# Will this change to a Trainium2 kernel pass its check?

The kernel runs 4 model parts in a row (deberta, vae, musicgen, opt350) on the 8 cores of one Trainium2 chip. It is written with Tile and Bass and kept as a source tree under src/, which a build step joins into one file. The check builds it, runs it in the instruction-level simulator with the race detector on, and compares the outputs with a reference. The source before the change passes.

## The change

~~~diff
--- a/src/common/norms.py
+++ b/src/common/norms.py
@@ -25,27 +25,27 @@
         if k:
             each(k - 1)
     each(2 * n - 1)
-def few_columns(kit, v, vb, mean, rstd, out, gain, bias, eps, key):
+def few_columns(kit, ps, scratch, out, gain, bias, eps, key):
     nc = kit.nc
-    _, tiles, cols = v.shape
+    vb, c, mean, rstd = scratch
+    _, tiles, cols = ps.shape
     size = tiles * P
     spread = lambda t: t.unsqueeze(1).to_broadcast([P, tiles, cols])
     wide = lambda t: t.unsqueeze(2).to_broadcast([P, tiles, cols])
-    sums = []
-    for i in range(2):
-        if sums:
-            nc.vector.tensor_scalar_mul(mean, sums[0][:], 1.0 / size)
-            nc.vector.tensor_sub(v, v, spread(mean))
-            nc.vector.tensor_mul(vb, v, v)
-        else:
-            nc.vector.tensor_copy(vb, v)
-        sums.append(kit.bank(key, [P, cols], i=i))
+    def add_up(i):
+        total = kit.bank(key, [P, cols], i=i)
         for k in range(tiles):
-            nc.tensor.matmul(sums[-1][:], kit.ones[:], vb[:, k, :], start=k == 0, stop=k == tiles - 1)
-    nc.vector.tensor_mul(v, v, wide(gain))
-    ln_exp(kit, rstd, sums[1][:], 1.0 / size, eps)
-    nc.vector.tensor_mul(v, v, spread(rstd))
-    nc.vector.tensor_add(out, v, wide(bias))
+            nc.tensor.matmul(total[:], kit.ones[:], vb[:, k, :], start=k == 0, stop=k == tiles - 1)
+        return total[:]
+    nc.vector.tensor_copy(vb, ps)
+    nc.vector.tensor_scalar_mul(mean, add_up(0), 1.0 / size)
+    nc.vector.tensor_sub(c, ps, spread(mean))
+    nc.scalar.activation(vb, c, ACT.Square)
+    total = add_up(1)
+    nc.vector.tensor_mul(c, c, wide(gain))
+    ln_exp(kit, rstd, total, 1.0 / size, eps)
+    nc.vector.tensor_mul(c, c, spread(rstd))
+    nc.vector.tensor_add(out, c, wide(bias))
 def ln_exp(kit, out, x, scale, eps):
     a = kit.nc.scalar
     a.activation(out, x, ACT.Ln, bias=kit.eps[:, eps : eps + 1], scale=scale)
--- a/src/common/order.py
+++ b/src/common/order.py
@@ -11,6 +11,8 @@
 def behind(kit, later, earlier, why="hand order"):
     if earlier is not None and not kit.by_hand:
         _dep(kit, later, earlier, mybir.DependencyClass.NoSync, why)
+def no_wait(kit, later, earlier, why):
+    kit.tc.declare_no_dep(_ins(later), _ins(earlier), reason=why)
 @contextmanager
 def by_hand(kit, *engines):
     e = mybir.EngineType
--- a/src/deberta/qkv.py
+++ b/src/deberta/qkv.py
@@ -21,8 +21,11 @@
             for k in range(KT):
                 self.nc.tensor.transpose(ps[:, k, :], self.kit.state["d_xn"][b][:, k:D:KT], self.kit.ident[:])
             copy = self.nc.scalar.copy if b % 2 else self.nc.vector.tensor_copy
-            copy(self.xT[:, :, 128 * b : 128 * b + 128], ps[:])
-            self.nc.vector.tensor_copy(self.xTq[:, :, 64 * b : 64 * b + 64], ps[:, :, ds(self.kit.pid("vector") // 4 * 64, 64)])
+            whole = copy(self.xT[:, :, 128 * b : 128 * b + 128], ps[:])
+            own = ps[:, :, ds(self.kit.pid("vector") // 4 * 64, 64)]
+            part = self.nc.vector.tensor_copy(self.xTq[:, :, 64 * b : 64 * b + 64], own)
+            if b % 2:
+                order.no_wait(self.kit, part, whole, "both read the bank")
             self.turns += 1
     def keys(self, c0, n, w, bias, i):
         ps = self.kit.bank("d.k", [128, n], i=i)
--- a/src/musicgen/ffn.py
+++ b/src/musicgen/ffn.py
@@ -35,7 +35,7 @@
         out = part[:, 4 * half : 4 * half + 4, :].rearrange("p a b -> p (a b)")
         nc.vector.scalar_tensor_tensor(out, x[:, cols], 0.125, ps[:], ALU.mult, ALU.add)
     (st["m_parts"],) = kit.post.scatter("m_part", (part[:], "R p S c -> S p R c"))
-    warm.up(kit, "m.warm", 6, 1)
+    warm.up(kit, "m.warm", 12, 1)
 def finish(kit):
     nc, total = kit.nc, kit.sb("m_sum")
     ps = kit.bank("m.sum", [128, 128])
--- a/src/opt350/attention.py
+++ b/src/opt350/attention.py
@@ -59,24 +59,26 @@
     meanwhile()
     warm.up(kit, "o.warm", 5)
     return mixes
-def layer_norm(kit, i, v, out, gain, bias):
-    scratch = kit.sb("o_ln", copy=i)
-    norms.few_columns(
-        kit, v[:], kit.sb("o_vb", copy=i)[:], scratch[:, 0, :], scratch[:, 1, :], out[:],
-        VECS.span(kit, gain, KT), VECS.span(kit, bias, KT), EPS, "o.ln",
-    )
+def begin(kit, ps, x, row):
+    nc = kit.nc
+    nc.tensor.matmul(ps[:].rearrange("p k c -> p (k c)"), kit.ident[:], x[:].rearrange("p k c -> p (k c)"), start=True, stop=False)
+    for f in range(KT):
+        nc.tensor.matmul(ps[:, f, :], row[0:1, 128 * f : 128 * f + 128], kit.ones[0:1, 0:B], start=False, stop=False)
+def layer_norm(kit, i, ps, out, gain, bias):
+    small = kit.sb("o_ln", copy=i)
+    scratch = (kit.sb("o_vb", copy=i)[:], kit.sb("o_v", copy=i)[:], small[:, 0, :], small[:, 1, :])
+    norms.few_columns(kit, ps[:], scratch, out[:], VECS.span(kit, gain, KT), VECS.span(kit, bias, KT), EPS, "o.ln")
 def run(kit, meanwhile):
     nc, st = kit.nc, kit.state
     queries_and_keys(kit)
     mixes = attend(kit, meanwhile)
-    v, x1 = kit.sb("o_v"), kit.sb("o_x1")
-    nc.vector.tensor_add(v[:], st["o_xT"][:], VECS.span(kit, "b_o", KT).unsqueeze(2).to_broadcast([128, KT, B]))
-    ps = kit.bank("o.wo", [128, KT, B])
+    x1 = st["o_x1"] = kit.sb("o_x1")
+    ps, mms = kit.bank("o.wo", [128, KT, B]), []
+    begin(kit, ps, st["o_xT"], st["o_bo"])
     for f in range(KT):
-        mms = accumulate(nc, ps[:, f, :], ((st["o_wo"][:, k, 128 * f : 128 * f + 128], mixes[:, k, :]) for k in range(KT)))
-        if f == 0:
-            kit.mark("o_mix", mms[0])
-    nc.vector.tensor_add(v[:], v[:], ps[:])
-    layer_norm(kit, 0, v, x1, "g_a", "b_a")
-    st["o_x1"] = x1
+        for k in range(KT):
+            w = st["o_wo"][:, k, 128 * f : 128 * f + 128]
+            mms.append(nc.tensor.matmul(ps[:, f, :], w, mixes[:, k, :], start=False, stop=f == k == KT - 1))
+    kit.mark("o_mix", mms[0])
+    layer_norm(kit, 0, ps, x1, "g_a", "b_a")
 
--- a/src/opt350/ffn.py
+++ b/src/opt350/ffn.py
@@ -1,7 +1,7 @@
 from src.common import warm
 from src.common.kit import BF16
 from src.common.matmul import accumulate
-from src.opt350.attention import layer_norm
+from src.opt350.attention import begin, layer_norm
 from src.opt350.config import B, D, FT, KT
 from src.opt350.plan import VECS
 def run(kit):
@@ -19,15 +19,14 @@
     part = kit.sb("o_part")
     nc.vector.tensor_copy(part[:], ps[:])
     (parts,) = kit.post.gather("o_part", (part[:], "R p k c -> S p R k c"))
-    warm.up(kit, "o.warm", 10, 1)
-    v = kit.sb("o_v", copy=1)
-    base = kit.sb("o_v", copy=0)
-    nc.vector.tensor_add(base[:], x1[:], VECS.span(kit, "b_down", KT).unsqueeze(2).to_broadcast([128, KT, B]))
     ps = kit.bank("o.sum", [128, KT, B])
-    accumulate(nc, ps[:], ((kit.ident[:], parts[:, r]) for r in range(8)))
-    nc.vector.tensor_add(v[:], ps[:], base[:])
+    begin(kit, ps, x1, st["o_bdown"])
+    warm.up(kit, "o.warm", 9, 1)
+    flat = ps[:].rearrange("p k c -> p (k c)")
+    for r in range(8):
+        nc.tensor.matmul(flat, kit.ident[:], parts[:, r].rearrange("p k c -> p (k c)"), start=False, stop=r == 7)
     y3T = kit.sb("o_y3T")
-    layer_norm(kit, 1, v, y3T, "g_m", "b_m")
+    layer_norm(kit, 1, ps, y3T, "g_m", "b_m")
     ps = kit.bank("o.y3", [B, D], BF16)
     for k in range(KT):
         nc.tensor.transpose(ps[:, 128 * k : 128 * k + 128], y3T[:, k, :], kit.ident[:])
--- a/src/opt350/load.py
+++ b/src/opt350/load.py
@@ -12,7 +12,7 @@
     return parts
 VECTORS = [vectors(VECS)]
 EARLY = [Load("o_K", cache_parts("opt350_k_past")), Load("o_V", cache_parts("opt350_v_past"))]
-FIRST = [tiles("o_w" + n, "opt350_w_" + n) for n in ("q", "k", "v")] + [row("o_bv", "opt350_b_v"), tiles("o_wo", "opt350_w_o", 4)]
+FIRST = [tiles("o_w" + n, "opt350_w_" + n) for n in ("q", "k", "v")] + [row("o_bo", "opt350_b_o"), row("o_bdown", "opt350_b_down"), row("o_bv", "opt350_b_v"), tiles("o_wo", "opt350_w_o", 4)]
 LATE = [tiles("o_up", "opt350_w_up"), tiles("o_down", "opt350_w_down")]
 def constants(kit):
     nc = kit.nc
--- a/src/opt350/plan.py
+++ b/src/opt350/plan.py
@@ -3,7 +3,7 @@
 from src.common.vectors import Pack, whole
 from src.opt350.config import B, D, FF, FT, KT
 VECS = Pack("o_vecs", "d_ffn", "end", [whole(k, "opt350_b_" + k, 1) for k in ("q", "k")] + [whole("b_up", "opt350_b_up", FT)] + [
-    whole(k, "opt350_" + k, KT) for k in ("b_o", "g_a", "b_a", "b_down", "g_m", "b_m")])
+    whole(k, "opt350_" + k, KT) for k in ("g_a", "b_a", "g_m", "b_m")])
 BANKS = {
     "o.vecs": (0,), "o.kT": (6, 7, 0), "o.xT": (0,), "o.qkv": (1, 2, 3), "o.s": (4,), "o.pT": (5,), "o.o": (6,), "o.wo": (0,),
     "o.ln": (6, 7), "o.up": (1,), "o.down": (2,), "o.sum": (5,), "o.y3": (3,),
@@ -17,6 +17,8 @@
         Buf("o_up", (KT, FF), BF16, "v_attn", "end"),
         Buf("o_down", (FT, D), BF16, "v_attn", "end"),
         Buf("o_bv", (128,), BF16, "v_c1", "o_qkv"),
+        Buf("o_bo", (D,), BF16, "v_c1", "o_attn"),
+        Buf("o_bdown", (D,), BF16, "v_c1", "end"),
         Buf("o_K", (B, 128), BF16, "d_attn", "m_cross"),
         Buf("o_V", (B, 128), BF16, "d_attn", "o_attn"),
         Buf("o_KT", (B, 129), BF16, "m_self", "o_attn"),
~~~

## Review

The change rewrites few_columns, starts PSUM accumulations early with an identity matmul, adds two bias rows and drops a dependency in qkv.py. Which phases bound the o_ tiles in the opt350 plan, and which banks do they use?

~~~text
$ cat -n src/opt350/plan.py | sed -n '1,70p'
1	from src.common.arena import Buf
2	from src.common.kit import BF16, F32
3	from src.common.vectors import Pack, whole
4	from src.opt350.config import B, D, FF, FT, KT
5	VECS = Pack("o_vecs", "d_ffn", "end", [whole(k, "opt350_b_" + k, 1) for k in ("q", "k")] + [whole("b_up", "opt350_b_up", FT)] + [
6	    whole(k, "opt350_" + k, KT) for k in ("b_o", "g_a", "b_a", "b_down", "g_m", "b_m")])
7	BANKS = {
8	    "o.vecs": (0,), "o.kT": (6, 7, 0), "o.xT": (0,), "o.qkv": (1, 2, 3), "o.s": (4,), "o.pT": (5,), "o.o": (6,), "o.wo": (0,),
9	    "o.ln": (6, 7), "o.up": (1,), "o.down": (2,), "o.sum": (5,), "o.y3": (3,),
10	    "o.warm": (1, 4),
11	}
12	def bufs():
13	    cols = (KT, B)
14	    return VECS.bufs() + [
15	        *(Buf("o_w" + n, (KT, 128), BF16, "v_c1", "o_qkv") for n in ("q", "k", "v")),
16	        Buf("o_wo", (KT, D), BF16, "v_c1", "o_attn"),
17	        Buf("o_up", (KT, FF), BF16, "v_attn", "end"),
18	        Buf("o_down", (FT, D), BF16, "v_attn", "end"),
19	        Buf("o_bv", (128,), BF16, "v_c1", "o_qkv"),
20	        Buf("o_K", (B, 128), BF16, "d_attn", "m_cross"),
21	        Buf("o_V", (B, 128), BF16, "d_attn", "o_attn"),
22	        Buf("o_KT", (B, 129), BF16, "m_self", "o_attn"),
23	        Buf("o_Q", (B, 64), BF16, "d_load", "o_attn"),
24	        Buf("o_vs", (128,), BF16, "d_load", "o_attn"),
25	        Buf("o_diag", (B, 2), BF16, "d_load", "o_attn"),
26	        Buf("o_new", (B, 2), BF16, "o_attn", "o_attn"),
27	        Buf("o_xT", cols, BF16, "o_qkv", "end"),
28	        Buf("o_P", (129,), BF16, "o_attn", "o_attn"),
29	        Buf("o_PT", (64,), BF16, "o_attn", "o_attn"),
30	        Buf("o_st", (4,), F32, "o_attn", "o_attn"),
31	        Buf("o_pn", (1,), F32, "o_attn", "o_attn"),
32	        Buf("o_mixT", (B,), BF16, "o_attn", "o_attn"),
33	        Buf("o_mixes", (8, B), BF16, "m_ffn", "o_attn"),
34	        Buf("o_v", cols, F32, "o_attn", "end", copies=2),
35	        Buf("o_vb", cols, BF16, "o_attn", "end", copies=2),
36	        Buf("o_ln", (2, B), F32, "o_attn", "end", copies=2),
37	        Buf("o_x1", cols, BF16, "o_attn", "end"),
38	        Buf("o_hf", (FT, B), F32, "o_attn", "end"),
39	        Buf("o_hid", (FT, B), BF16, "o_attn", "end"),
40	        Buf("o_part", cols, BF16, "o_attn", "end"),
41	        Buf("o_parts", (8, *cols), BF16, "o_attn", "end"),
42	        Buf("o_y3T", cols, BF16, "end", "end"),
43	        Buf("o_y3", (D,), BF16, "end", "end"),
44	    ]
~~~

Lines 12 to 44 give the phases: o_wo spans v_c1 to o_attn, o_xT is BF16, o_v and o_vb have two copies; o.sum is bank 5, o.wo bank 0, o.warm banks 1 and 4. What does attention.py do before and around the new accumulation?

~~~text
$ cat -n src/opt350/attention.py | sed -n '1,80p'
1	from src.common import norms, softmax, warm
2	from src.common.kit import ALU, BF16, F32
3	from src.common.matmul import accumulate
4	from src.opt350.config import B, EPS, KT, PAST
5	from src.opt350.plan import VECS
6	def take_rows(kit):
7	    nc, rows = kit.nc, kit.state["m_rows"]
8	    ps = kit.bank("o.xT", [128, KT, B])
9	    mms = accumulate(nc, ps[:], ((kit.ident[:], rows[:, r]) for r in range(8)))
10	    kit.mark("o_in", mms[0])
11	    xT = kit.state["o_xT"] = kit.sb("o_xT")
12	    nc.vector.tensor_add(xT[:], ps[:], kit.state["m_xq"][:])
13	def queries_and_keys(kit):
14	    nc, st = kit.nc, kit.state
15	    xT, Q, KTt = (st[n] for n in ("o_xT", "o_Q", "o_KT"))
16	    ps = {}
17	    for i, n in enumerate("qk"):
18	        ps[n] = kit.bank("o.qkv", [128, B], i=i)
19	        accumulate(nc, ps[n][:], ((st["o_w" + n][:, k, :], xT[:, k, :]) for k in range(KT)))
20	    flat = Q[:].rearrange("p b c -> p (b c)")
21	    for h in range(2):
22	        r = slice(64 * h, 64 * h + 64)
23	        out = flat[r, 32 * h : 32 * h + 65 * (B - 1) + 1 : 65]
24	        nc.vector.tensor_scalar(out, ps["q"][r, :], VECS.column(kit, "q")[r, :], 0.125, ALU.add, ALU.mult)
25	    nc.vector.tensor_scalar_add(KTt[:, :, PAST], ps["k"][:], VECS.column(kit, "k"))
26	def values(kit):
27	    nc, st = kit.nc, kit.state
28	    xT, vs = st["o_xT"], st["o_vs"]
29	    ps = kit.bank("o.qkv", [B, 128], i=2)
30	    pairs = [(xT[:, k, :], st["o_wv"][:, k, :]) for k in range(KT)]
31	    accumulate(nc, ps[:], [(kit.ones[0:1, 0:B], st["o_bv"][0:1, :])] + pairs)
32	    nc.scalar.copy(vs[0:B, 0:64], ps[:, 0:64])
33	    nc.scalar.copy(vs[32 : 32 + B, 64:128], ps[:, 64:128])
34	def attend(kit, meanwhile):
35	    nc, st = kit.nc, kit.state
36	    s = kit.bank("o.s", [64, PAST + 1])
37	    accumulate(nc, s[:], ((st["o_Q"][:, b, :], st["o_KT"][:, b, :]) for b in range(B)))
38	    prob, sm = kit.sb("o_P"), kit.sb("o_st")
39	    softmax.peak(kit, s[:], prob[0:64, :], sm)
40	    values(kit)
41	    softmax.divide(kit, prob[0:64, :], sm, nc.vector)
42	    ps = kit.bank("o.pT", [128, 64], BF16)
43	    nc.tensor.transpose(ps[:], prob[0:64, 0:PAST], kit.ident[0:64, 0:64])
44	    pn, new = kit.sb("o_pn"), kit.sb("o_new")
45	    nc.vector.tensor_copy(pn[0:64, :], prob[0:64, PAST : PAST + 1])
46	    nc.vector.tensor_scalar_mul(new[0:64], st["o_diag"][0:64], pn[0:64, :])
47	    PT = kit.sb("o_PT")
48	    nc.vector.tensor_copy(PT[:], ps[:])
49	    o = kit.bank("o.o", [128, B, 2])
50	    nc.tensor.matmul(o[:].rearrange("p b h -> p (b h)"), st["o_vs"][0:64, :], new[0:64].rearrange("p b h -> p (b h)"), start=True, stop=False)
51	    two = PT[:].rearrange("p (h b) -> p b h", h=2)
52	    for b in range(B):
53	        nc.tensor.matmul(o[:, b, :], st["o_V"][:, b, :], two[:, b, :], start=False, stop=b == B - 1)
54	    mixT = kit.sb("o_mixT")
55	    for h in range(2):
56	        r = slice(64 * h, 64 * h + 64)
57	        nc.vector.tensor_copy(mixT[r, :], o[r, :, h])
58	    (mixes,) = kit.post.gather("o_mix", (mixT[:], "R p c -> S p R c"))
59	    meanwhile()
60	    warm.up(kit, "o.warm", 5)
61	    return mixes
62	def layer_norm(kit, i, v, out, gain, bias):
63	    scratch = kit.sb("o_ln", copy=i)
64	    norms.few_columns(
65	        kit, v[:], kit.sb("o_vb", copy=i)[:], scratch[:, 0, :], scratch[:, 1, :], out[:],
66	        VECS.span(kit, gain, KT), VECS.span(kit, bias, KT), EPS, "o.ln",
67	    )
68	def run(kit, meanwhile):
69	    nc, st = kit.nc, kit.state
70	    queries_and_keys(kit)
71	    mixes = attend(kit, meanwhile)
72	    v, x1 = kit.sb("o_v"), kit.sb("o_x1")
73	    nc.vector.tensor_add(v[:], st["o_xT"][:], VECS.span(kit, "b_o", KT).unsqueeze(2).to_broadcast([128, KT, B]))
74	    ps = kit.bank("o.wo", [128, KT, B])
75	    for f in range(KT):
76	        mms = accumulate(nc, ps[:, f, :], ((st["o_wo"][:, k, 128 * f : 128 * f + 128], mixes[:, k, :]) for k in range(KT)))
77	        if f == 0:
78	            kit.mark("o_mix", mms[0])
79	    nc.vector.tensor_add(v[:], v[:], ps[:])
80	    layer_norm(kit, 0, v, x1, "g_a", "b_a")
~~~

Which files of src/ define or use few_columns, the banks, the warm matmuls, the row loads, and the names ones and ident?

~~~text
$ grep -rnE 'few_columns|def bank|def sb|def up\(|def row|def tiles|def mark|\.ones\b|ident *=|def _dep|no_dep|"m_part"|o_mix\b|class Load|EARLY|FIRST|LATE' src
src/opt350/attention.py:31:    accumulate(nc, ps[:], [(kit.ones[0:1, 0:B], st["o_bv"][0:1, :])] + pairs)
src/opt350/attention.py:58:    (mixes,) = kit.post.gather("o_mix", (mixT[:], "R p c -> S p R c"))
src/opt350/attention.py:64:    norms.few_columns(
src/opt350/attention.py:78:            kit.mark("o_mix", mms[0])
src/opt350/load.py:14:EARLY = [Load("o_K", cache_parts("opt350_k_past")), Load("o_V", cache_parts("opt350_v_past"))]
src/opt350/load.py:15:FIRST = [tiles("o_w" + n, "opt350_w_" + n) for n in ("q", "k", "v")] + [row("o_bv", "opt350_b_v"), tiles("o_wo", "opt350_w_o", 4)]
src/opt350/load.py:16:LATE = [tiles("o_up", "opt350_w_up"), tiles("o_down", "opt350_w_down")]
src/deberta/output.py:4:def rows(kit):
src/deberta/attention.py:65:            self.kit.nc.tensor.matmul(self.score[0][:, 0:512], self.kit.ones[:], self.kit.filler[:], start=True, stop=True)
src/deberta/attention.py:120:    def tiles(self):
src/deberta/attention.py:122:        inputs = [st[n] for n in ("d_QT", "d_QT2", "d_KT", "d_T", "d_V", "d_early")] + [self.kit.anti, self.kit.ident, self.kit.ones, self.kit.filler]
src/deberta/ffn.py:40:    def up(self, t, k):
src/deberta/ffn.py:68:    def tiles(self):
src/deberta/load.py:7:def rows_of_x(kit):
src/deberta/load.py:34:FIRST = [Load("d_w" + n, narrow("deberta_w_" + n)) for n in ("k", "q", "v")]
src/deberta/load.py:35:LOADS = FIRST + [Load("d_wo", wo_parts), row("d_bo", "deberta_b_o"), tiles("d_up", "deberta_w_up", 1)]
src/musicgen/plan.py:41:        Buf("m_part", (8, 128), BF16, "m_ffn", "o_attn"),
src/musicgen/attention.py:6:def rows_in(kit):
src/musicgen/ffn.py:30:    part = kit.sb("m_part")
src/musicgen/ffn.py:37:    (st["m_parts"],) = kit.post.scatter("m_part", (part[:], "R p S c -> S p R c"))
src/musicgen/load.py:10:LATE = [tiles("m_wco", "musicgen_w_co", 4)]
src/vae/attention.py:86:    accumulate(nc, ps[:], [(kit.ones[0:1, :], st["v_bo"][0:1, :])] + pairs)
src/vae/load.py:32:EARLY = [Load("v_c1", conv_parts("vae_w_c1")), Load("v_c2", conv_parts("vae_w_c2"))]
src/schedule.py:21:    ("m_part", [Land("m_parts")]),
src/schedule.py:22:    ("o_mix", [Land("o_mixes")]),
src/schedule.py:37:        loads = d_load.LOADS + v_load.EARLY + o_load.EARLY + v_load.LOADS + m_load.LOADS + o_load.VECTORS + o_load.FIRST + m_load.LATE + o_load.LATE
src/schedule.py:53:            v_layer.store(kit, kit.marks["o_mix"])
src/common/warm.py:2:def up(kit, key, n, i=0):
src/common/warm.py:5:        kit.nc.tensor.matmul(ps[:], kit.ones[:], kit.filler[:], start=True, stop=True)
src/common/kit.py:19:    def sb(self, name, **kw):
src/common/kit.py:21:    def bank(self, key, shape, dtype=F32, i=0):
src/common/kit.py:23:    def mark(self, name, inst):
src/common/arena.py:49:    def sb(self, name, copy=0, shape=None, dtype=None):
src/common/arena.py:56:    def bank(self, key, i, shape, dtype):
src/common/stream.py:2:class Load:
src/common/stream.py:5:def tiles(buf, name, k=None):
src/common/stream.py:11:def row(buf, name):
src/common/order.py:5:def _dep(kit, later, earlier, kind, why):
src/common/consts.py:19:    kit.ident, kit.anti, kit.ones, kit.ident32, kit.filler, kit.eps = (kit.sb(n) for n in names)
src/common/consts.py:21:    nc.vector.memset(kit.ones[:], 1.0)
(46 lines in all)
~~~

Lines 14 to 33 of attention.py and the grep show one caller of few_columns, and values using kit.ones with o_bv. Hazards: arena room and neighbours for o_bo and o_bdown, load queue counts, early use of banks 0 and 5, the declared no-dependency. How does schedule.py order loads and phases?

~~~text
$ cat -n src/schedule.py | sed -n '1,80p'
1	from src.common import arena, consts, norms, order, stream
2	from src.common.exchange import Land, Post
3	from src.deberta import config as d_config, layer as d_layer, load as d_load, output as d_output, plan as d_plan
4	from src.musicgen import config as m_config, ffn as m_ffn, layer as m_layer, load as m_load, plan as m_plan
5	from src.opt350 import attention as o_attention, config as o_config, ffn as o_ffn, load as o_load, plan as o_plan
6	from src.vae import config as v_config, conv as v_conv, layer as v_layer, load as v_load, plan as v_plan
7	STAGES = [
8	    "d_load", "d_qkv", "d_attn", "d_mix", "d_ffn", "d_out", "v_c1", "v_c2", "v_qkv", "v_attn", "v_out",
9	    "m_self", "m_cross", "m_ffn", "o_qkv", "o_attn", "end",
10	]
11	MEETINGS = [
12	    ("d_mix", [Land("d_recv")]),
13	    *((f"v_gn{i}", [Land("v_all", i, (8, 4, 4))]) for i in (0, 1)),
14	    ("v_gn2", [Land("v_all", 2, (8, 4, 2)), Land("v_xs")]),
15	    ("y0", ()),
16	    ("m_odd", [Land("m_odd", rows=64)]),
17	    ("m_mix0", [Land("m_mixes", 0)]),
18	    ("m_mix1", [Land("m_mixes", 1)]),
19	    ("y1", ()),
20	    ("m_rows", [Land("m_rows")]),
21	    ("m_part", [Land("m_parts")]),
22	    ("o_mix", [Land("o_mixes")]),
23	    ("m_sum", [Land("m_y2")]),
24	    ("o_part", [Land("o_parts")]),
25	]
26	def shard_spec():
27	    return {**d_config.SHARDS, **v_config.SHARDS, **m_config.SHARDS, **o_config.SHARDS}
28	def run(kit):
29	    bufs = consts.bufs(STAGES[0], STAGES[-1]) + d_plan.bufs() + v_plan.bufs() + m_plan.bufs() + o_plan.bufs()
30	    table = arena.plan(bufs, STAGES)
31	    banks = {**d_plan.BANKS, **v_plan.BANKS, **m_plan.BANKS, **o_plan.BANKS}
32	    sb_pool, ps_pool = arena.pools(kit.tc)
33	    with sb_pool as sb, ps_pool as ps:
34	        kit.arena = arena.Arena(kit.tc, sb, ps, table, banks)
35	        consts.build(kit)
36	        norms.table(kit)
37	        loads = d_load.LOADS + v_load.EARLY + o_load.EARLY + v_load.LOADS + m_load.LOADS + o_load.VECTORS + o_load.FIRST + m_load.LATE + o_load.LATE
38	        kit.stream = stream.Stream(kit, loads)
39	        d_layer.start(kit)
40	        constants(kit)
41	        with order.by_hand(kit):
42	            kit.post = Post(kit, MEETINGS)
43	            d_layer.run(kit, lambda k: v_conv.take(kit, k))
44	            v_plan.VECS.turn(kit, "v.vecs")
45	            v_layer.run(kit, lambda: while_second_norm(kit), [("o_bv", "v_gn0"), ("o_wo", "v_gn1")])
46	            d_output.send(kit, kit.marks["v_s"])
47	            m_layer.hand_over(kit, lambda: m_load.memory(kit))
48	            fills = [while_self_gathers, after_self, while_cross_gathers, after_cross]
49	            m_layer.run(kit, [lambda f=f: f(kit) for f in fills])
50	            o_attention.take_rows(kit)
51	            d_output.store(kit, kit.marks["o_in"])
52	            o_attention.run(kit, lambda: m_ffn.finish(kit))
53	            v_layer.store(kit, kit.marks["o_mix"])
54	            o_ffn.run(kit)
55	def constants(kit):
56	    v_load.constants(kit)
57	    m_load.constants(kit)
58	    o_load.constants(kit)
59	def while_second_norm(kit):
60	    d_output.rows(kit)
61	    m_plan.VECS.turn(kit, "m.vecs")
62	def while_self_gathers(kit):
63	    kit.stream.issue("m_wco", gate=kit.marks["m_in"])
64	    o_load.turn_keys(kit)
65	def after_self(kit):
66	    kit.stream.issue("o_down", gate=kit.marks["m_mix0"])
67	def while_cross_gathers(kit):
68	    o_plan.VECS.turn(kit, "o.vecs")
69	def after_cross(kit):
70	    v_layer.send(kit, kit.marks["m_mix1"])
~~~

The previous lines named schedule.py line 37 as the place that joins the load lists and arena.py lines 49 and 56 as the placement calls. How does arena.py place the buffers by phase, and does it guard reuse of bytes and banks?

~~~text
$ cat -n src/common/arena.py | sed -n '1,80p'
1	from dataclasses import dataclass
2	from concourse import mybir
3	import concourse.bass as bass
4	from src.common.kit import P
5	LIMIT = 207 * 1024
6	ALIGN = 64
7	BANK = 2048
8	@dataclass
9	class Buf:
10	    name: str
11	    shape: tuple
12	    dtype: object
13	    first: str
14	    last: str
15	    copies: int = 1
16	    offset: int = -1
17	    def bytes(self):
18	        n = mybir.dt.size(self.dtype)
19	        for d in self.shape:
20	            n *= d
21	        return -(-n // ALIGN) * ALIGN
22	def _first_fit(bufs, at):
23	    placed, offsets = [], {}
24	    for b in bufs:
25	        lo, hi, need = at[b.first], at[b.last], b.bytes() * b.copies
26	        assert lo <= hi, b.name
27	        busy = sorted((offsets[o.name], offsets[o.name] + o.bytes() * o.copies) for o in placed if at[o.first] <= hi and at[o.last] >= lo)
28	        off = 0
29	        for s, e in busy:
30	            if off + need <= s:
31	                break
32	            off = max(off, e)
33	        offsets[b.name] = off
34	        placed.append(b)
35	    return max(offsets[b.name] + b.bytes() * b.copies for b in bufs), offsets
36	def plan(bufs, stages):
37	    at = {s: i for i, s in enumerate(stages)}
38	    size, span = (lambda b: b.bytes() * b.copies), (lambda b: at[b.last] - at[b.first])
39	    keys = [lambda b: (-size(b), at[b.first]), lambda b: (-span(b), -size(b)), lambda b: -size(b) * (1 + span(b)), lambda b: (at[b.first], -size(b))]
40	    top, offsets = min((_first_fit(sorted(bufs, key=k), at) for k in keys), key=lambda r: r[0])
41	    assert top <= LIMIT, f"SBUF plan needs {top} bytes of {LIMIT}"
42	    for b in bufs:
43	        b.offset = offsets[b.name]
44	    return {b.name: b for b in bufs}
45	class Arena:
46	    def __init__(self, tc, sb_pool, ps_pool, table, banks):
47	        self.tc, self.sb_pool, self.ps_pool, self.table, self.banks = tc, sb_pool, ps_pool, table, banks
48	        self.count = 0
49	    def sb(self, name, copy=0, shape=None, dtype=None):
50	        b = self.table[name]
51	        assert copy < b.copies
52	        self.count += 1
53	        return self.sb_pool.tile(
54	            [P, *(shape or b.shape)], dtype or b.dtype, name=f"{name}_{self.count}", offset=b.offset + copy * b.bytes()
55	        )
56	    def bank(self, key, i, shape, dtype):
57	        self.count += 1
58	        return self.ps_pool.tile(list(shape), dtype, name=f"{key}_{self.count}", offset=self.banks[key][i] * BANK)
59	def pools(tc):
60	    return (
61	        tc.tile_pool(name="sb", bufs=1),
62	        tc.tile_pool(name="ps", bufs=1, space=bass.MemoryType.PSUM),
63	    )
~~~

The previous grep placed _dep at order.py line 5 and the mark and bank helpers in kit.py. Which instructions of qkv.py does the declare_no_dep concern?

~~~text
$ cat -n src/deberta/qkv.py | sed -n '1,75p'
1	from src.common import order, warm
2	from src.common.kit import ALU, BF16, ds
3	from src.common.matmul import accumulate
4	from src.deberta import biases
5	from src.deberta.config import D, KB, KT
6	class Projections:
7	    def __init__(self, kit):
8	        self.kit, self.nc, st = kit, kit.nc, kit.state
9	        self.wq, self.wk, self.wv = st["d_wq"], st["d_wk"], st["d_wv"]
10	        self.xT, self.xTq, self.QT, self.QT2, self.KT, self.V = (kit.sb("d_" + n) for n in ("xT", "xTq", "QT", "QT2", "KT", "V"))
11	        st.update(d_QT=self.QT, d_QT2=self.QT2, d_KT=self.KT, d_V=self.V)
12	        self.turns = 0
13	    def pairs_of_heads(self):
14	        self.wk10, self.wq22 = (self.kit.sb("d_w2", copy=i) for i in range(2))
15	        for at, src in ((0, 64), (64, 0)):
16	            self.nc.vector.tensor_copy(self.wk10[:, :, at : at + 64], self.wk[:, :, src : src + 64])
17	            self.nc.vector.tensor_copy(self.wq22[:, :, at : at + 64], self.wq[:, :, 128:192])
18	    def turn(self, blocks):
19	        for b in blocks:
20	            ps = self.kit.bank("d.xT", [128, KT, 128], BF16, self.turns % 3)
21	            for k in range(KT):
22	                self.nc.tensor.transpose(ps[:, k, :], self.kit.state["d_xn"][b][:, k:D:KT], self.kit.ident[:])
23	            copy = self.nc.scalar.copy if b % 2 else self.nc.vector.tensor_copy
24	            copy(self.xT[:, :, 128 * b : 128 * b + 128], ps[:])
25	            self.nc.vector.tensor_copy(self.xTq[:, :, 64 * b : 64 * b + 64], ps[:, :, ds(self.kit.pid("vector") // 4 * 64, 64)])
26	            self.turns += 1
27	    def keys(self, c0, n, w, bias, i):
28	        ps = self.kit.bank("d.k", [128, n], i=i)
29	        accumulate(self.nc, ps[:], ((w[:, k, 0:128], self.xT[:, k, c0 : c0 + n]) for k in range(KT)))
30	        self.nc.scalar.add(self.KT[:, 0, c0 : c0 + n], ps[:], biases.column(self.kit, bias))
31	    def keys_third(self):
32	        w = self.wk[:, :, 128:192]
33	        ps = [self.kit.bank("d.k", [128, 512], i=i) for i in range(2)]
34	        for k in range(KT):
35	            for i in range(2):
36	                out = ps[i][64 * i : 64 * i + 64, :]
37	                self.nc.tensor.matmul(out, w[:, k, :], self.xT[:, k, 512 * i : 512 * i + 512], start=k == 0, stop=k == KT - 1)
38	        bias = biases.column(self.kit, "k2")
39	        for i in range(2):
40	            rows = slice(64 * i, 64 * i + 64)
41	            self.nc.scalar.add(self.KT[rows, 1, 512 * i : 512 * i + 512], ps[i][rows, :], bias[rows, :])
42	        ps = self.kit.bank("d.k", [128, 256])
43	        accumulate(self.nc, ps[0:64, :], ((w[:, k, :], self.xT[:, k, 1024:1280]) for k in range(KT)))
44	        self.nc.scalar.add(self.KT[0:64, 1, 1024:1280], ps[0:64, :], bias[0:64, :])
45	    def queries(self, t, w, bias):
46	        for i, (c0, n) in enumerate(((0, 128), (128, 512))):
47	            ps = self.kit.bank("d.q", [128, n], i=i)
48	            accumulate(self.nc, ps[:], ((w[:, k, 0:128], self.xTq[:, k, c0 : c0 + n]) for k in range(KT)))
49	            self.nc.vector.tensor_scalar(self.QT[:, t, c0 : c0 + n], ps[:], biases.column(self.kit, bias), 0.125, ALU.add, ALU.mult)
50	    def swap(self):
51	        for to, src in ((0, 64), (64, 0)):
52	            self.nc.vector.tensor_copy(self.QT2[to : to + 64, :], self.QT[src : src + 64, 0, :])
53	    def values(self, blocks):
54	        for b in blocks:
55	            ps = self.kit.bank("d.v", [128, 192], i=b % 2)
56	            accumulate(self.nc, ps[:], ((self.xT[:, k, 128 * b : 128 * b + 128], self.wv[:, k, :]) for k in range(KT)))
57	            (self.nc.scalar.copy if b % 2 else self.nc.vector.tensor_copy)(self.V[:, b, :], ps[:])
58	def own_rows_T(kit):
59	    nc, xo = kit.nc, kit.state["d_xo"]
60	    xoT = kit.state["d_xoT"] = kit.sb("d_xoT")
61	    for hf in range(2):
62	        ps = kit.bank("d.v", [128, KT, 80], BF16, hf)
63	        for k in range(KT):
64	            nc.tensor.transpose(ps[:, k, :], xo[0:80, hf, 128 * k : 128 * k + 128], kit.ident[0:80, 0:80])
65	        nc.vector.tensor_copy(xoT[:, :, 80 * hf : 80 * hf + 80], ps[:])
66	def run(kit):
67	    p = Projections(kit)
68	    with order.by_hand(kit, "pe", "dve", "act"):
69	        kit.pid("vector")
70	        warm.up(kit, "d.q", 9)
71	        p.turn(range(KB))
72	        p.pairs_of_heads()
73	        biases.turn(kit)
74	        p.keys(0, 512, p.wk, "k01", 0)
75	        p.keys(512, 512, p.wk10, "k10", 1)
~~~

Lines 20 to 25 of qkv.py show both copies reading one rotating bank; schedule.py lines 37 and 45 show o_load.FIRST issued with stops named o_bv and o_wo. How does stream.py issue loads placed ahead of o_bv, and which semaphores and gates cover them?

~~~text
$ cat -n src/common/stream.py | sed -n '1,70p'
1	from src.common import order
2	class Load:
3	    def __init__(self, buf, parts, key=None):
4	        self.buf, self.parts, self.key = buf, parts, key or buf
5	def tiles(buf, name, k=None):
6	    def parts(ins):
7	        src = ins[name][:, :].rearrange("(k p) n -> p k n", p=128)
8	        step = k or src.shape[1]
9	        return [((slice(None), slice(a, a + step)), src[:, a : a + step]) for a in range(0, src.shape[1], step)]
10	    return Load(buf, parts)
11	def row(buf, name):
12	    return Load(buf, lambda ins: [((slice(0, 1), slice(None)), ins[name][:].rearrange("(a c) -> a c", a=1))])
13	def vectors(pack):
14	    return Load(pack.name + "_rows", pack.parts)
15	RING = 12
16	class Stream:
17	    def __init__(self, kit, loads):
18	        self.kit, self.todo, self.last = kit, list(loads), None
19	        self.sems, self.count = [kit.tc.alloc_semaphore(f"stream{i}") for i in range(RING)], 0
20	    def issue(self, upto, gate=None):
21	        n = [l.key for l in self.todo].index(upto) + 1
22	        for load in self.todo[:n]:
23	            self._load(load, gate)
24	            gate = None
25	        self.todo = self.todo[n:]
26	    def _load(self, load, gate):
27	        kit = self.kit
28	        t = kit.state[load.key] = kit.sb(load.buf)
29	        sem, done = self.sems[self.count % RING], {}
30	        self.count += 1
31	        with kit.tc.tile_critical(name="load_" + load.key, done=done) as section:
32	            parts = load.parts(kit.ins)
33	            for at, src in parts:
34	                kit.nc.sync.dma_start(out=t[at], in_=src).then_inc(sem, 16)
35	            done[(sem, 16 * len(parts))] = [t]
36	        order.after(kit, section, gate, "stream gate")
37	        self.put(section)
38	    def put(self, dma):
39	        order.behind(self.kit, dma, self.last, "stream order")
40	        self.last = dma
~~~

Where does the library define declare_no_dep?

~~~text
$ grep -rnE 'no_dep|nodep|NoDep' lib/concourse
(library or docs, not printed)
~~~

The grep of src/ put _dep at order.py line 5, and schedule.py line 41 runs the layers under order.by_hand. What does by_hand switch on, and what kinds of dependency do after and behind add?

~~~text
$ cat -n src/common/order.py | sed -n '1,50p'
1	from contextlib import contextmanager
2	from concourse import mybir
3	def _ins(x):
4	    return x if isinstance(x, mybir.Instruction) else x.ins
5	def _dep(kit, later, earlier, kind, why):
6	    info = mybir.DependencyInfo(kind, mybir.DependencyReason.DATA)
7	    kit.tc.add_manual_dep(_ins(later), _ins(earlier).name, info, reason=why)
8	def after(kit, later, earlier, why="hand order"):
9	    if earlier is not None:
10	        _dep(kit, later, earlier, mybir.DependencyClass.Sync, why)
11	def behind(kit, later, earlier, why="hand order"):
12	    if earlier is not None and not kit.by_hand:
13	        _dep(kit, later, earlier, mybir.DependencyClass.NoSync, why)
14	@contextmanager
15	def by_hand(kit, *engines):
16	    e = mybir.EngineType
17	    names = {"pe": e.PE, "dve": e.DVE, "act": e.Activation, "pool": e.Pool, "sp": e.SP}
18	    with kit.tc.manual_schedule(engines={names[n] for n in engines or names}):
19	        kit.by_hand = True
20	        yield
21	        kit.by_hand = False
~~~

stream.py lines 15 to 35 show a ring of 12 semaphores, load number modulo 12, so two new loads shift every later partner; declare_no_dep stands in tile_rust.pyi lines 707 and 717. What is the complete list of loads and issue points, and which partners share a semaphore?

~~~text
$ grep -rnE '\.issue\(|LOADS *=|LOADS|^(EARLY|FIRST|LATE|VECTORS)|tiles\("|row\("|Load\("|vectors\(|stream\.put|in gates|b_o"|kit\.state\[load|mark\("m_|mark\("v_' src
src/opt350/plan.py:6:    whole(k, "opt350_" + k, KT) for k in ("b_o", "g_a", "b_a", "b_down", "g_m", "b_m")])
src/opt350/attention.py:73:    nc.vector.tensor_add(v[:], st["o_xT"][:], VECS.span(kit, "b_o", KT).unsqueeze(2).to_broadcast([128, KT, B]))
src/opt350/load.py:13:VECTORS = [vectors(VECS)]
src/opt350/load.py:14:EARLY = [Load("o_K", cache_parts("opt350_k_past")), Load("o_V", cache_parts("opt350_v_past"))]
src/opt350/load.py:15:FIRST = [tiles("o_w" + n, "opt350_w_" + n) for n in ("q", "k", "v")] + [row("o_bv", "opt350_b_v"), tiles("o_wo", "opt350_w_o", 4)]
src/opt350/load.py:16:LATE = [tiles("o_up", "opt350_w_up"), tiles("o_down", "opt350_w_down")]
src/deberta/layer.py:7:    kit.stream.issue("o_V")
src/deberta/layer.py:10:    kit.stream.issue("o_vecs_rows", gate=ffn.project(kit))
src/deberta/load.py:22:            kit.stream.put(nc.sync.dma_start(out=T[part : part + 64, h, :], in_=src))
src/deberta/load.py:29:        kit.stream.put(nc.sync.dma_start(out=xo[0:64, hf, :], in_=x[ds(c * 128 + (256 + 64 * hf), 64), :]))
src/deberta/load.py:30:        kit.stream.put(nc.sync.dma_start(out=xo[64:80, hf, :], in_=x[ds(small + 64 * hf, 16), :]))
src/deberta/load.py:34:FIRST = [Load("d_w" + n, narrow("deberta_w_" + n)) for n in ("k", "q", "v")]
src/deberta/load.py:35:LOADS = FIRST + [Load("d_wo", wo_parts), row("d_bo", "deberta_b_o"), tiles("d_up", "deberta_w_up", 1)]
src/deberta/load.py:36:LOADS += [tiles("d_down", "deberta_w_down", 6), row("d_bdown", "deberta_b_down"), vectors(VECS)]
src/deberta/load.py:40:    kit.stream.issue("d_wv")
src/deberta/load.py:43:    kit.stream.issue("d_vecs_rows")
src/musicgen/attention.py:10:    kit.mark("m_in", nc.tensor.matmul(ps[:], kit.state["m_shift"][0:64, :], odd[0:64, 1, :], start=False, stop=True))
src/musicgen/load.py:7:LOADS = [Load("m_mem", lambda ins: [((slice(None),), ins["musicgen_mem"][:, :])])]
src/musicgen/load.py:8:LOADS += [tiles("m_w" + n, "musicgen_w_" + n) for n in ("q", "k", "v", "ck", "cv", "cq")]
src/musicgen/load.py:9:LOADS += [vectors(VECS), tiles("m_wo", "musicgen_w_o", 4), tiles("m_up", "musicgen_w_up"), tiles("m_down", "musicgen_w_down")]
src/musicgen/load.py:10:LATE = [tiles("m_wco", "musicgen_w_co", 4)]
src/vae/layer.py:4:    conv.run(kit, [lambda: attention.turn_keys_weight(kit), fill], [lambda l=l, g=g: kit.stream.issue(l, gate=kit.marks[g]) for l, g in loads])
src/vae/attention.py:67:    kit.mark("v_s", mms[0])
src/vae/load.py:32:EARLY = [Load("v_c1", conv_parts("vae_w_c1")), Load("v_c2", conv_parts("vae_w_c2"))]
src/vae/load.py:33:LOADS = [tiles("v_w" + n, "vae_w_" + n) for n in ("k", "v", "q", "o")] + [row("v_bo", "vae_b_o"), vectors(VECS)]
src/schedule.py:37:        loads = d_load.LOADS + v_load.EARLY + o_load.EARLY + v_load.LOADS + m_load.LOADS + o_load.VECTORS + o_load.FIRST + m_load.LATE + o_load.LATE
src/schedule.py:63:    kit.stream.issue("m_wco", gate=kit.marks["m_in"])
src/schedule.py:66:    kit.stream.issue("o_down", gate=kit.marks["m_mix0"])
src/common/stream.py:13:def vectors(pack):
src/common/stream.py:28:        t = kit.state[load.key] = kit.sb(load.buf)
~~~

The lists are complete. Counting loads from 0, o_bv and o_wo move from 34 and 35 to 36 and 37, and o_down from 38 to 40, whose ring partner is 28, m_up. What do the docs say about done counts of critical sections, semaphores reused, and declared absent dependencies?

~~~text
$ grep -rnE 'no_dep|done=|tile_critical|alloc_semaphore|read.{0,30}same bank|two reader|readers|semaphore.{0,60}(reus|share|earlier|previous|cumul)' docs
(library or docs, not printed)
~~~

02-tile.md line 147 counts done values from section entry and lets sections share semaphores; line 327 warns that removing a dependency of a PSUM read can drop the next tile's wait. What does tile_rust.pyi, pointed to at lines 707 and 717, say of this removal?

~~~text
$ cat -n lib/concourse/tile_rust.pyi | sed -n '695,770p'
(library or docs, not printed)
~~~

The stub lines 706 to 726 give only the signatures of declare_no_dep and do not show the removal's effect on waits; the page 02-tile.md line 327 gives a warning. The question for the check is whether the ScalarE read of an odd d.xT bank stays ordered before the next tile's transposes, with arena room and load partners left open.

## Verdict

1. The change declares no dependency from the VectorE copy of ps into xTq onto the copy of the same ps into xT (qkv.py lines 24 and 25) for odd b.
2. Before, for odd b, nc.scalar.copy read ps first and the VectorE copy likely waited for it, since 02-tile.md line 327 counts a PSUM read with writes. The VectorE read could then stand for both.
3. Line 20 reuses the banks by turns % 3. The transposes of block 4 take the index of block 1, all within p.turn(range(KB)) at line 71. Line 327 warns that a declare_no_dep from or onto a PSUM read can also drop waits of the tile that takes the same bytes next. Likely the transposes wait for the VectorE read only, while the ScalarE read is still open. This weighs most: a data race.
4. Ring (stream.py lines 15 to 35): new loads 34 and 35 pair with 22 and 23, m_wv and m_wck; o_down, now 40, pairs with 28, m_up. 02-tile.md line 147 lets sections share semaphores. Whether the increments are ordered is open, weighed low.
5. Arena: arena.py lines 22 to 41 separate overlapping phases and assert 207 * 1024 bytes. The room for o_bo and o_bdown was not summed, so it is open.
6. Bank 5 is opened earlier by o.sum; opt350 puts o.pT there, o.warm uses 1 and 4. Other models' banks were not read: open, likely harmless.

Forecast: data race.

## The check

~~~text
tile_stack_deberta_vae_musicgen_opt350.py: 41 modules, 1730 lines
E   concourse.bass_interp.WorkerRaceCondition: Worker process crashed during simulation: 1 (exit code 1), 2 (exit code 1), 3 (exit code 1), 4 (exit code 1), 5 (exit code 1), 6 (exit code 1), 7 (exit code 1), 8 (exit code 1)
E   Worker 1 raised bass_rust.PsumBankConflict: PSUM bank conflict (core 0): DVE READ(d.xT_37_248) and the earlier Activation READ(d.xT_37_248) both use PSUM bank 1, partitions 0-31, and nothing orders them: the earlier instruction is Activation instruction #4 and engine DVE is only synchronized with Activation instructions through #0. Two engines may not access one 2048-byte PSUM bank within the same 32-partition quadrant at the same time, reads included and whether or not their bytes overlap (here partitions 0-127 on Activation and 0-127 on DVE): the bank is one single-ported RAM per partition and the hardware does not arbitrate. On trn2 the NEFF runs to completion and NRT reports TRAINIUM_NC_ERROR_TYPE_PSUM_COLLISION (NRT_EXEC_COMPLETED_WITH_ERR, code 1004), a colliding read can return corrupted data and a colliding Activation or DVE write is mostly dropped; measured for every pairing of a PE write, an Activation read or write and a DVE read or write in one block, clean across quadrants and across banks. Order the two with a semaphore wait, or put them on different banks. (neuron-
E   Prior Instruction I-255 : ACT TensorCopy wait:S[PE_88]>=21 out=[dt.bfloat16@d_xT_29_219_set+128:[[7680, 128], [1280, 6], [1, 128]]] in=[dt.bfloat16@d.xT_37_248_set:[[768, 128], [1, 768]]]  update:S[Activation_88]++1 layer=timed_kernel
E   Current Instruction I-256 : DVE TensorCopy wait:S[PE_88]>=21 out=[dt.bfloat16@d_xTq_30_220_set+64:[[3840, 128], [640, 6], [1, 64]]] in=[dt.bfloat16@d.xT_37_248_set:R[DVE_tmp_7150][[768, 128], [128, 6], [1, 64]]]  update:S[DVE_88]++1 layer=timed_kernel
E   Prior READ AP: PhysicalAccessPattern(ap=[[768, 128], [1, 768]], offset=0, dtype=dt.bfloat16, dynamic_ap_info=None, memref='d.xT_37_248', memsetref='d.xT_37_248_set', shape_register=None, bass_ap=None)
E   Current READ AP: PhysicalAccessPattern(ap=[[768, 128], [128, 6], [1, 64]], offset=0, dtype=dt.bfloat16, dynamic_ap_info=None, memref='d.xT_37_248', memsetref='d.xT_37_248_set', shape_register=None, bass_ap=None)
E   Prior Instruction Traceback:
E     File "test_sim_stack_deberta_vae_musicgen_opt350.py", line 1161, in test_tile_stack_deberta_vae_musicgen_opt350
E       _rtest()
E     File "test_sim_stack_deberta_vae_musicgen_opt350.py", line 867, in test_tile_stack_deberta_vae_musicgen_opt350
E       _ret = tile_stack_deberta_vae_musicgen_opt350_kernel(tc, ins, outs)
E     File "src/main.py:6, in tile_stack_deberta_vae_musicgen_opt350_kernel
E       schedule__run(common_kit__Kit(tc, ins, outs))
E     File "src/schedule.py:39, in schedule__run
E       deberta_layer__start(kit)
E     File "src/deberta/layer.py:5, in deberta_layer__start
E       deberta_qkv__run(kit)
E     File "src/deberta/qkv.py:74, in deberta_qkv__run
E       p.turn(range(deberta_config__KB))
E     File "src/deberta/qkv.py:24, in turn
E       whole = copy(self.xT[:, :, 128 * b : 128 * b + 128], ps[:])
E   Current Instruction Traceback:
E     File "test_sim_stack_deberta_vae_musicgen_opt350.py", line 1161, in test_tile_stack_deberta_vae_musicgen_opt350
E       _rtest()
E     File "test_sim_stack_deberta_vae_musicgen_opt350.py", line 867, in test_tile_stack_deberta_vae_musicgen_opt350
E       _ret = tile_stack_deberta_vae_musicgen_opt350_kernel(tc, ins, outs)
E     File "src/main.py:6, in tile_stack_deberta_vae_musicgen_opt350_kernel
E       schedule__run(common_kit__Kit(tc, ins, outs))
E     File "src/schedule.py:39, in schedule__run
E       deberta_layer__start(kit)
E     File "src/deberta/layer.py:5, in deberta_layer__start
E       deberta_qkv__run(kit)
E     File "src/deberta/qkv.py:74, in deberta_qkv__run
E       p.turn(range(deberta_config__KB))
E     File "src/deberta/qkv.py:26, in turn
E       part = self.nc.vector.tensor_copy(self.xTq[:, :, 64 * b : 64 * b + 64], own)
E   (The other workers' errors are in this exception's `raised`, and on stderr.)
1 failed
~~~

## Finding the cause

The check shows a collision of the two reads themselves in PSUM bank 1, not the later reuse by transposes that the verdict weighed most. Does the kernel pass once the declared absence of a dependency is gone and the rest of the change stays?

The message is a PsumBankConflict on bank 1. The Activation copy of d.xT_37_248 (qkv.py line 24, I-255) and the DVE copy of the same tile (qkv.py line 26, I-256) both wait only for S[PE_88]>=21, and DVE is synchronized with Activation only through #0 while the copy is #4. Both read the full 128 partitions of one single-ported bank. The order.no_wait call on odd b, added by the change, took away the wait that had put the DVE copy behind the Activation copy. Its reason, that both only read the bank, does not hold for PSUM. The patch removes this call and its helper in order.py, so Tile again orders the two reads. The opt350 and musicgen parts of the change stay.

~~~diff
--- a/src/common/order.py
+++ b/src/common/order.py
@@ -11,8 +11,6 @@
 def behind(kit, later, earlier, why="hand order"):
     if earlier is not None and not kit.by_hand:
         _dep(kit, later, earlier, mybir.DependencyClass.NoSync, why)
-def no_wait(kit, later, earlier, why):
-    kit.tc.declare_no_dep(_ins(later), _ins(earlier), reason=why)
 @contextmanager
 def by_hand(kit, *engines):
     e = mybir.EngineType
--- a/src/deberta/qkv.py
+++ b/src/deberta/qkv.py
@@ -21,11 +21,9 @@
             for k in range(KT):
                 self.nc.tensor.transpose(ps[:, k, :], self.kit.state["d_xn"][b][:, k:D:KT], self.kit.ident[:])
             copy = self.nc.scalar.copy if b % 2 else self.nc.vector.tensor_copy
-            whole = copy(self.xT[:, :, 128 * b : 128 * b + 128], ps[:])
+            copy(self.xT[:, :, 128 * b : 128 * b + 128], ps[:])
             own = ps[:, :, ds(self.kit.pid("vector") // 4 * 64, 64)]
-            part = self.nc.vector.tensor_copy(self.xTq[:, :, 64 * b : 64 * b + 64], own)
-            if b % 2:
-                order.no_wait(self.kit, part, whole, "both read the bank")
+            self.nc.vector.tensor_copy(self.xTq[:, :, 64 * b : 64 * b + 64], own)
             self.turns += 1
     def keys(self, c0, n, w, bias, i):
         ps = self.kit.bank("d.k", [128, n], i=i)
~~~

The bank conflict at qkv.py likely disappears, since the DVE copy waits for the Activation copy again. The kernel likely passes; the shifted semaphore partners of the stream and the earlier opening of bank 5 by o.sum remain places where another failure could show.

~~~text
tile_stack_deberta_vae_musicgen_opt350.py: 41 modules, 1726 lines
Relative error of output 0 in the simulator: 3.256e-03
Relative error of output 1 in the simulator: 4.112e-03
Relative error of output 2 in the simulator: 4.833e-03
Relative error of output 3 in the simulator: 1.130e-02
1 passed
~~~

The fix was run again with one part left out at a time (lines of the changed kernel):
- src/common/order.py:14: not needed, the check passes without it.
- src/deberta/qkv.py:24: not needed, the check passes without it.
- src/deberta/qkv.py:26: needed, the last part left.

What is left of the fix, which passes:

~~~diff
--- a/src/deberta/qkv.py
+++ b/src/deberta/qkv.py
@@ -23,9 +23,7 @@
             copy = self.nc.scalar.copy if b % 2 else self.nc.vector.tensor_copy
             whole = copy(self.xT[:, :, 128 * b : 128 * b + 128], ps[:])
             own = ps[:, :, ds(self.kit.pid("vector") // 4 * 64, 64)]
-            part = self.nc.vector.tensor_copy(self.xTq[:, :, 64 * b : 64 * b + 64], own)
-            if b % 2:
-                order.no_wait(self.kit, part, whole, "both read the bank")
+            self.nc.vector.tensor_copy(self.xTq[:, :, 64 * b : 64 * b + 64], own)
             self.turns += 1
     def keys(self, c0, n, w, bias, i):
         ps = self.kit.bank("d.k", [128, n], i=i)
~~~

## Why

For odd b, `turn` in src/deberta/qkv.py reads one d.xT tile twice: the Activation copy into xT and the DVE copy into xTq. The added `order.no_wait` call declared no dependency between them. In the failing run both instructions, I-255 and I-256, waited only for S[PE_88]>=21, and the simulator reported PsumBankConflict on bank 1. With that call taken out and the rest of the change kept, the check passes, which isolates it as the cause.

The verdict slipped at step 2: it put the most weight on a data race of later transposes with the Activation read, while the reported conflict was between the two reads themselves.

In these runs, the Activation and DVE copies of one d.xT tile failed once declared independent, and held where that declaration was absent.

Read before the verdict: src/opt350/plan.py:1-70, src/opt350/attention.py:1-80, src/schedule.py:1-80, src/common/arena.py:1-80, src/deberta/qkv.py:1-75, src/common/stream.py:1-70, src/common/order.py:1-50, lib/concourse/tile_rust.pyi:695-770.
